# Will this change to a Trainium2 kernel pass its check?

The kernel runs 3 model parts in a row (mamba780, stable3, mt5d) on the 8 cores of one Trainium2 chip. It is written with Tile and Bass and kept as a source tree under src/, which a build step joins into one file. The check builds it, runs it in the instruction-level simulator with the race detector on, and compares the outputs with a reference. The source before the change passes.

## The change

~~~diff
--- a/src/common/arena.py
+++ b/src/common/arena.py
@@ -4,7 +4,7 @@
 KB = 1024
 BANK = 2 * KB
 LIMIT = 212_800
-SIZES = {"keys": 60 * KB, "vals": 60 * KB + 128, "proj": 37 * KB + 512, "inbox": 32_960, "fixed": 18 * KB}
+SIZES = {"keys": 60 * KB, "vals": 60 * KB + 128, "proj": 37 * KB + 512, "inbox": 25 * KB, "fixed": 20 * KB}
 REGIONS = {name: sum(list(SIZES.values())[:i]) for i, name in enumerate(SIZES)}
 assert sum(SIZES.values()) <= LIMIT
 FRAMES = {
@@ -24,6 +24,7 @@
     "stable.tail": ("keys", 48_640),
     "mt5.weights": ("keys", 0),
     "outbox": ("keys", 51_200),
+    "mt5.memory": ("keys", 53_760),
     "mt5.work": ("vals", 0),
 }
 class Frame:
--- a/src/common/banks.py
+++ b/src/common/banks.py
@@ -5,8 +5,8 @@
     "link": (1,), "val": (0,), "mix": (2,), "part": (0, 1, 5, 7), "squares": (3,), "y0": (2,),
     "turn": (6, 7, 3, 4), "s_hT": (0, 5, 1), "project": (2,), "windows": (3, 4, 7, 6), "scores": (5, 0, 1),
     "by_sequence": (3,), "spread": (0, 7, 5), "values": (4, 2), "y1_a": (1,), "y1_r": (7,), "y1_rows": (7,),
-    "gains": (5,), "memT": (5, 6), "mem_keys": (5, 6), "mem_values": (5, 6), "mem_turn": (1,), "stats": (0,),
-    "a_qkv": (1, 2, 3), "a_score": (1, 2), "a_turn": (0,), "mixed": (4, 7), "mixed_turn": (3,), "back": (3, 4),
+    "gains": (5,), "memT": (5, 6), "mem_keys": (5, 6), "mem_values": (5, 6), "mem_turn": (1,), "stats": (0, 5),
+    "a_qkv": (1, 2, 3), "a_score": (1, 2), "a_turn": (0,), "mixed": (4,), "back": (3, 4),
     "c_q": (5,), "c_score": (1, 6), "c_turn": (5, 0), "gate_up": (1, 2), "down": (2,),
 }
 
--- a/src/common/softmax.py
+++ b/src/common/softmax.py
@@ -6,12 +6,15 @@
         self.top, self.low, self.total, self.inv = (frame.tile(f"{name}_{t}", [rows, groups], F4) for t in ("top", "low", "total", "inv"))
         self.prob = frame.tile(name + "_prob", [rows, groups, n], BF)
     def peak(self, g, score):
+        self.k.nc.vector.tensor_reduce(self.top[:, g : g + 1], score, AX.X, OP.max)
+    def lower(self, g):
         one = slice(g, g + 1)
-        self.k.nc.vector.tensor_reduce(self.top[:, one], score, AX.X, OP.max)
         self.k.nc.vector.tensor_scalar(self.low[:, one], self.top[:, one], self.minus, None, OP.mult)
     def exp(self, g, score):
         one = slice(g, g + 1)
         self.k.nc.scalar.activation(self.prob[:, g, :], score, FN.Exp, bias=self.low[:, one], scale=self.scale, accum_out=self.total[:, one])
-    def invert(self):
-        self.k.nc.vector.reciprocal(self.inv[:], self.total[:])
+    def norm(self, g):
+        one = slice(g, g + 1)
+        self.k.nc.vector.reciprocal(self.inv[:, one], self.total[:, one])
+        self.k.nc.vector.tensor_scalar(self.prob[:, g, :], self.prob[:, g, :], self.inv[:, one], None, OP.mult)
 
--- a/src/main.py
+++ b/src/main.py
@@ -4,7 +4,7 @@
 ALL = ("core_a", "core_b", "hbm")
 BY_COLUMN = ("mamba780_w_z", "mamba780_w_dt", "stable3_w_q", "stable3_w_k", "stable3_w_v", "mt5d_w_gate", "mt5d_w_up")
 BY_ENTRY = ("mamba780_dt_bias", "mamba780_a_log", "mamba780_skip", "mamba780_g_o")
-BY_ROW = ("mamba780_w_o", "mt5d_mem")
+BY_ROW = ("mamba780_w_o",)
 BY_HEAD = ("stable3_k_past", "stable3_v_past")
 def input_shard_spec():
     spec = {name: (None, ALL) for name in BY_COLUMN}
--- a/src/mamba780/load.py
+++ b/src/mamba780/load.py
@@ -10,9 +10,8 @@
     act.dma_start(out=m.g_a[:], in_=ins["mamba780_g_a"].rearrange("(p j) -> p j", j=KT))
     act.dma_start(out=m.w_dt[:], in_=ins["mamba780_w_dt"].rearrange("(p j) n -> p j n", j=KT))
     state = ins["mamba780_w_u"].rearrange("(p j) n -> p j n", j=KT)[:, 0:FIRST_ROWS, WIDE:]
+    m.dt_bias, m.a_log = (row_to_all(k, m.work, n, ins["mamba780_" + n], BF, queue=act) for n in ("dt_bias", "a_log"))
     act.dma_start(out=m.w_state[0][:], in_=state)
-    m.mem = m.work.tile("mem", list(ins["mt5d_mem"].shape), BF)
-    act.dma_start(out=m.mem[:], in_=ins["mt5d_mem"][:, :])
 def load_weights(k, m):
     ins = k.ins
     wu = ins["mamba780_w_u"].rearrange("(p j) n -> p j n", j=KT)
@@ -25,13 +24,11 @@
         (m.w_o, pieces(m.w_o[:], ins["mamba780_w_o"].rearrange("(c p) n -> p c n", p=P), 1)),
     )
 def load_small(k, m):
-    act, pool, ins, w = k.nc.scalar, k.nc.gpsimd, k.ins, m.work
+    act, ins, w = k.nc.scalar, k.ins, m.work
     m.taps_own = w.tile("taps_own", [TAPS, OWN], BF)
     m.taps_state = w.tile("taps_state", [TAPS, NU * P - OWN], BF)
     act.dma_start(out=m.taps_state[:], in_=ins["mamba780_taps"][:, WIDE:])
     m.g_o = w.tile("g_o", [NCH, P], BF)
     act.dma_start(out=m.g_o[:], in_=ins["mamba780_g_o"].rearrange("(c p) -> c p", p=P))
-    m.a_log = row_to_all(k, w, "a_log", ins["mamba780_a_log"], BF)
-    m.dt_bias = row_to_all(k, w, "dt_bias", ins["mamba780_dt_bias"], BF)
-    m.skip = row_to_all(k, w, "skip", ins["mamba780_skip"], BF)
+    m.skip = row_to_all(k, w, "skip", ins["mamba780_skip"], BF, queue=act)
 
--- a/src/mt5d/attend.py
+++ b/src/mt5d/attend.py
@@ -3,7 +3,7 @@
 from src.common.softmax import Softmax
 from src.common.types import BF, F4, FN, OP, P
 from src.mt5d.config import B, HE, MEM, NK, NM, OWN_HEADS, SCALE
-from src.mt5d.norm import column, stats
+from src.mt5d.norm import HALVES, Stats
 HEADS = [slice(h * HE, (h + 1) * HE) for h in range(OWN_HEADS)]
 def project_back(k, d, name, every, w_o, x):
     nc, w = k.nc, d.work
@@ -25,70 +25,80 @@
 def mask(k, d):
     k.nc.gpsimd.memset(d.mask[:], 0.0)
     select(k.nc, d.mask[:], OP.is_ge, MASKED, 1, -1)
-def weigh_values(k, d, soft, pT, v, msg, name):
-    nc = k.nc
-    banks = [k.bank("mixed", [B, HE], F4, h) for h in range(OWN_HEADS)]
+def weigh_values(k, pT, v, msg):
+    ps = k.bank("mixed", [P, B], F4)
     for h, part in enumerate(HEADS):
-        chain(nc, banks[h][:], ((p, v[c][:, part]) for c, p in enumerate(pT[h])))
-    soft.invert()
-    mix = d.work.tile(name + "_mix", [B, P], BF)
-    for h, part in enumerate(HEADS):
-        nc.vector.tensor_scalar(mix[:, part], banks[h][:], soft.inv[:, h : h + 1], None, OP.mult)
-    back = k.bank("mixed_turn", [P, B], BF)
-    flip(k, back[:], mix[:])
-    nc.vector.tensor_copy(msg[:], back[:])
+        chain(k.nc, ps[part, :], ((v[c][:, part], p) for c, p in enumerate(pT[h])))
+    k.nc.vector.tensor_copy(msg[:], ps[:])
 def self_attend(k, d, x, msg, gap):
     nc, w = k.nc, d.work
     xg, sq = w.tile("a_xg", [P, NK, B], BF), w.tile("a_sq", [P, NK, B], BF)
-    nc.vector.tensor_tensor(xg[:], x, d.gain[:, 0:NK].unsqueeze(2).to_broadcast([P, NK, B]), OP.mult)
-    nc.scalar.activation(sq[:], x, FN.Square)
     qps, kps, vps = k.bank("a_qkv", [P, B], F4, 0), k.bank("a_qkv", [P, B], F4, 1), k.bank("a_qkv", [B, P], F4, 2)
-    rstd = stats(k, d, "a", sq)
+    row, col = Stats(k, d, "a", sq), Stats(k, d, "a_col", sq, column=True)
+    for half, part in enumerate(HALVES):
+        nc.scalar.activation(sq[:, part, :], x[:, part, :], FN.Square)
+        gain = d.gain[:, 0:NK][:, part].unsqueeze(2).to_broadcast([P, NK // 2, B])
+        nc.vector.tensor_tensor(xg[:, part, :], x[:, part, :], gain, OP.mult)
+        row.add(half)
+    rstd = row.rstd()
     chain(nc, qps[:], ((d.w_q[:, j, :], xg[:, j, :]) for j in range(NK)))
     chain(nc, kps[:], ((d.w_k[:, j, :], xg[:, j, :]) for j in range(NK)))
-    chain(nc, vps[:], ((xg[:, j, :], d.w_v[:, j, :]) for j in range(NK)))
-    rcol = column(k, d, "a", sq)
+    value = [(xg[:, j, :], d.w_v[:, j, :]) for j in range(NK)]
+    chain(nc, vps[:], value[HALVES[0]], last=False)
     qT, kT, v = w.tile("a_q", [P, B], BF), w.tile("a_k", [P, B], BF), w.tile("a_v", [B, P], BF)
     nc.vector.tensor_tensor(qT[:], qps[:], rstd[:], OP.mult)
     nc.vector.tensor_tensor(kT[:], kps[:], rstd[:], OP.mult)
     score = w.tile("a_score", [B, OWN_HEADS, B], F4)
     soft = Softmax(k, w, "a", B, OWN_HEADS, B, 1.0)
+    banks = [k.bank("a_score", [B, B], F4, h) for h in range(OWN_HEADS)]
     for h, part in enumerate(HEADS):
-        ps = k.bank("a_score", [B, B], F4, h)
-        nc.tensor.matmul(ps[:], lhsT=qT[part, :], rhs=kT[part, :], start=True, stop=True)
-        nc.vector.scalar_tensor_tensor(score[:, h, :], ps[:], SCALE, d.mask[:], OP.mult, OP.add)
+        nc.tensor.matmul(banks[h][:], lhsT=qT[part, :], rhs=kT[part, :], start=True, stop=True)
+    chain(nc, vps[:], value[HALVES[1]], first=False)
+    for half in range(2):
+        col.add(half)
+    rcol = col.rstd()
+    for h in range(OWN_HEADS):
+        nc.vector.scalar_tensor_tensor(score[:, h, :], banks[h][:], SCALE, d.mask[:], OP.mult, OP.add)
         soft.peak(h, score[:, h, :])
+        soft.lower(h)
         soft.exp(h, score[:, h, :])
     nc.vector.tensor_scalar(v[:], vps[:], rcol[:], None, OP.mult)
     gap()
     pps, pT = k.bank("a_turn", [B, OWN_HEADS, B], BF), w.tile("a_pT", [B, OWN_HEADS, B], BF)
     for h in range(OWN_HEADS):
+        soft.norm(h)
         flip(k, pps[:, h, :], soft.prob[:, h, :])
     nc.scalar.copy(pT[:], pps[:])
-    weigh_values(k, d, soft, [[pT[:, h, :]] for h in range(OWN_HEADS)], [v[:]], msg, "a")
+    weigh_values(k, [[pT[:, h, :]] for h in range(OWN_HEADS)], [v[:]], msg)
 def cross_attend(k, d, xb, sq, msg, between):
     nc, w = k.nc, d.work
-    qps = k.bank("c_q", [P, B], F4)
-    chain(nc, qps[:], ((d.w_cq[:, j, :], xb[:, j, :]) for j in range(NK)))
+    qps, col = k.bank("c_q", [P, B], F4), Stats(k, d, "c_col", sq, column=True)
+    for half, part in enumerate(HALVES):
+        chain(nc, qps[:], ((d.w_cq[:, j, :], xb[:, j, :]) for j in range(NK)[part]), first=half == 0, last=half == 1)
+        col.add(half)
     qT = w.tile("c_q", [P, B], BF)
     nc.vector.tensor_copy(qT[:], qps[:])
-    rcol = column(k, d, "c", sq)
+    rcol = col.rstd()
     plus, minus = w.tile("c_plus", [B, 1], F4), w.tile("c_minus", [B, 1], F4)
-    nc.vector.tensor_scalar(minus[:], rcol[:], -SCALE, None, OP.mult)
-    nc.vector.tensor_scalar(plus[:], rcol[:], SCALE, None, OP.mult)
     soft = Softmax(k, w, "c", B, OWN_HEADS, MEM, (plus, minus))
     for h, part in enumerate(HEADS):
         ps = k.bank("c_score", [B, MEM], F4, h)
         for at, n in ((0, 512), (512, MEM - 512)):
             nc.tensor.matmul(ps[:, at : at + n], lhsT=qT[part, :], rhs=d.kT[part, at : at + n], start=True, stop=True)
         soft.peak(h, ps[:])
+        if h == 0:
+            nc.vector.tensor_scalar(minus[:], rcol[:], -SCALE, None, OP.mult)
+            nc.vector.tensor_scalar(plus[:], rcol[:], SCALE, None, OP.mult)
+        soft.lower(h)
         soft.exp(h, ps[:])
-    between()
     pT = w.tile("c_pT", [P, OWN_HEADS, NM, B], BF)
     for h in range(OWN_HEADS):
+        soft.norm(h)
+        if h == 0:
+            between()
         pps = k.bank("c_turn", [P, NM, B], BF, h)
         for c in range(NM):
             flip(k, pps[:, c, :], soft.prob[:, h, c * P : (c + 1) * P])
-        nc.vector.tensor_copy(pT[:, h, :, :], pps[:])
-    weigh_values(k, d, soft, [[pT[:, h, c, :] for c in range(NM)] for h in range(OWN_HEADS)], [d.v[:, c, :] for c in range(NM)], msg, "c")
+        (nc.vector.tensor_copy if h else nc.scalar.copy)(pT[:, h, :, :], pps[:])
+    weigh_values(k, [[pT[:, h, c, :] for c in range(NM)] for h in range(OWN_HEADS)], [d.v[:, c, :] for c in range(NM)], msg)
 
--- a/src/mt5d/config.py
+++ b/src/mt5d/config.py
@@ -5,7 +5,6 @@
 HEAD_CORES = 6
 MEM = 640
 NM = MEM // 128
-OWN_MEM = MEM // 8
 HID = 2048
 OWN_HID = HID // 8
 NH = OWN_HID // 128
--- a/src/mt5d/ffn.py
+++ b/src/mt5d/ffn.py
@@ -2,21 +2,24 @@
 from src.common.pe import chain
 from src.common.types import BF, CORES, F4, FN, OP, P
 from src.mt5d.config import B, GELU_A, GELU_B, NH, NK
-from src.mt5d.norm import stats
+from src.mt5d.norm import HALVES, Stats
 def hidden(k, d, xb, sq, msg, between):
     nc, w = k.nc, d.work
     wide = [P, NH, B]
     xg = w.tile("f_xg", [P, NK, B], BF)
-    for part in (slice(0, 3), slice(3, NK)):
-        gain = d.gain[:, 2 * NK : 3 * NK][:, part].unsqueeze(2).to_broadcast([P, 3, B])
+    ps, stats = [k.bank("gate_up", wide, F4, i) for i in range(2)], Stats(k, d, "m", sq)
+    for t in ps:
+        nc.tensor.matmul(t[:].rearrange("p c b -> p (c b)"), lhsT=k.consts.ident[:], rhs=k.consts.zero[:, 0 : NH * B], start=True, stop=False)
+    for half, part in enumerate(HALVES):
+        gain = d.gain[:, 2 * NK : 3 * NK][:, part].unsqueeze(2).to_broadcast([P, NK // 2, B])
         nc.vector.tensor_tensor(xg[:, part, :], xb[:, part, :], gain, OP.mult)
-    ps = [k.bank("gate_up", wide, F4, i) for i in range(2)]
-    for i, wt in enumerate((d.w_gate, d.w_up)):
-        for c in range(NH):
-            chain(nc, ps[i][:, c, :], ((wt[:, j, c * P : (c + 1) * P], xg[:, j, :]) for j in range(NK)))
-        if i == 0:
-            rstd = stats(k, d, "m", sq)
+        stats.add(half)
+        if half == 1:
+            rstd = stats.rstd()
             between()
+        for i, wt in enumerate((d.w_gate, d.w_up)):
+            for c in range(NH):
+                chain(nc, ps[i][:, c, :], ((wt[:, j, c * P : (c + 1) * P], xg[:, j, :]) for j in range(NK)[part]), first=False, last=half == 1 and c == NH - 1)
     rows = rstd[:].unsqueeze(1).to_broadcast(wide)
     g, u, a, t = (w.tile("f_" + n, wide, F4) for n in "guat")
     nc.vector.tensor_tensor(g[:], ps[0][:], rows, OP.mult)
--- a/src/mt5d/memory.py
+++ b/src/mt5d/memory.py
@@ -1,21 +1,23 @@
 from src.common.pe import chain, flip
-from src.common.types import BF, CORES, F4, P
-from src.mt5d.config import NK, NM, OWN_MEM
-CUT = 6
-def share(k, mem, msg):
-    ps = k.bank("memT", [P, NK, OWN_MEM], BF)
+from src.common.types import BF, F4, P
+from src.mt5d.config import MEM, NK, NM
+BANKS = ((0, 512), (512, MEM - 512))
+def turn(k, d):
     for j in range(NK):
-        flip(k, ps[:, j, :], mem[:, j * P : (j + 1) * P])
-    k.nc.scalar.copy(msg[:], ps[:])
-def project(k, memT, w, out, bank):
-    for i, (a, b) in enumerate(((0, CUT), (CUT, CORES))):
-        ps = k.bank(bank, [P, b - a, OWN_MEM], F4, i)
-        chain(k.nc, ps[:], ((w[:, j, :], memT[:, a:b, j, :]) for j in range(NK)))
-        k.nc.vector.tensor_copy(out[:, a * OWN_MEM : b * OWN_MEM], ps[:].rearrange("p r n -> p (r n)"))
-def keys(k, d, memT):
-    project(k, memT, d.w_ck, d.kT, "mem_keys")
-def values(k, d, memT):
-    project(k, memT, d.w_cv, d.vT, "mem_values")
+        ps = k.bank("memT", [P, NM, P], BF, j)
+        for c in range(NM):
+            flip(k, ps[:, c, :], d.mem[:, c, j * P : (j + 1) * P])
+        (k.nc.vector.tensor_copy if j % 2 else k.nc.scalar.copy)(d.memT[:, j, :], ps[:].rearrange("p c n -> p (c n)"))
+def project(k, d, w, out, stage, banks=(0, 1)):
+    for i in banks:
+        at, n = BANKS[i]
+        ps = k.bank(stage, [P, n], F4, i)
+        chain(k.nc, ps[:], ((w[:, j, :], d.memT[:, j, at : at + n]) for j in range(NK)))
+        k.nc.vector.tensor_copy(out[:, at : at + n], ps[:])
+def keys(k, d, banks):
+    project(k, d, d.w_ck, d.kT, "mem_keys", banks)
+def values(k, d):
+    project(k, d, d.w_cv, d.vT, "mem_values")
     ps = k.bank("mem_turn", [P, NM, P], BF)
     for c in range(NM):
         flip(k, ps[:, c, :], d.vT[:, c * P : (c + 1) * P])
--- a/src/mt5d/norm.py
+++ b/src/mt5d/norm.py
@@ -1,17 +1,16 @@
 from src.common.norms import rsqrt_mean
 from src.common.pe import chain
-from src.common.types import F4, FN, P
+from src.common.types import F4, P
 from src.mt5d.config import B, D, EPS, NK
-def squares(k, sq, x):
-    for g in range(2):
-        part = slice(3 * g, 3 * g + 3)
-        k.nc.scalar.activation(sq[:, part, :], x[:, part, :], FN.Square)
-def stats(k, d, name, sq):
-    ps = k.bank("stats", [P, B], F4)
-    chain(k.nc, ps[:], ((k.consts.ones[:], sq[:, j, :]) for j in range(NK)))
-    return rsqrt_mean(k, d.work, name, ps[:], D, EPS)
-def column(k, d, name, sq):
-    ps = k.bank("stats", [B, 1], F4)
-    chain(k.nc, ps[:], ((sq[:, j, :], k.consts.ones[:, 0:1]) for j in range(NK)))
-    return rsqrt_mean(k, d.work, name + "_col", ps[:], D, EPS)
+HALVES = (slice(0, NK // 2), slice(NK // 2, NK))
+class Stats:
+    def __init__(self, k, d, name, sq, column=False):
+        self.k, self.d, self.name, self.sq, self.column = k, d, name, sq, column
+        self.ps = k.bank("stats", [B, 1] if column else [P, B], F4, column)
+    def add(self, half):
+        ones, blocks = self.k.consts.ones, range(NK)[HALVES[half]]
+        pairs = [(self.sq[:, j, :], ones[:, 0:1]) if self.column else (ones[:], self.sq[:, j, :]) for j in blocks]
+        chain(self.k.nc, self.ps[:], pairs, first=half == 0, last=half == 1)
+    def rstd(self):
+        return rsqrt_mean(self.k, self.d.work, self.name, self.ps[:], D, EPS)
 
--- a/src/mt5d/plan.py
+++ b/src/mt5d/plan.py
@@ -10,9 +10,11 @@
     d.w_o, d.w_co = (f.tile("d_w_" + n, [P, NK, D], BF) for n in ("o", "co"))
     d.w_gate, d.w_up = (f.tile("d_w_" + n, [P, NK, OWN_HID], BF) for n in ("gate", "up"))
     d.w_down = f.tile("d_w_down", [P, HID // P, P], BF)
-    d.tiles = {n: getattr(d, n) for n in ("w_ck", "w_cv", "w_q", "w_k", "w_v", "w_cq", "w_o", "w_co", "w_gate", "w_up", "w_down")}
+    d.mem = f.tile("d_mem", [P, NM, D], BF)
+    d.tiles = {n: getattr(d, n) for n in ("mem", "w_ck", "w_cv", "w_q", "w_k", "w_v", "w_cq", "w_o", "w_co", "w_gate", "w_up", "w_down")}
     d.kT, d.vT = (f.tile(n, [P, MEM], BF) for n in ("d_kT", "d_vT"))
     d.v = f.tile("d_v", [P, NM, P], BF)
+    d.memT = k.arena.frame("mt5.memory").tile("d_memT", [P, NK, MEM], BF)
     return d
 def plan_work(k, d):
     d.work = k.arena.frame("mt5.work")
--- a/src/schedule.py
+++ b/src/schedule.py
@@ -28,10 +28,9 @@
     "cross": ((P, dc.B), BF, False),
     "hidden": ((P, dc.NH * dc.B), BF, False),
     "y2": ((dc.B, P), BF, False),
-    "memT": ((P, dc.NK, dc.OWN_MEM), BF, False),
 }
 def run(k, stack):
-    k.x = x = Exchange(k, stack, MESSAGES, ("mix", "y0", "memT"))
+    k.x = x = Exchange(k, stack, MESSAGES, ("mix", "y0"))
     stack.enter_context(k.tc.manual_schedule(engines={ENG.PE, ENG.DVE, ENG.Activation, ENG.SP}))
     m, s = m_plan(k), s_plan.plan(k)
     switch(k, LOGS)
@@ -46,7 +45,6 @@
     s_norm.weights(k, s)
     soft.masks(k, s)
     mamba(k, m, x)
-    memory.share(k, m.mem, x.mine["memT"])
     s_plan.plan_cache(k, s)
     s_load.load_keys(k, s, 0, 8)
     s_load.load_weights(k, s, (1, 2))
@@ -113,7 +111,7 @@
         values.values(k, s, i, x.mine[f"heads{i}"])
         x.gather(f"heads{i}")
     k.stream.hold(x.ready(f"heads{i}"))
-    k.stream.load(*d_load.parts(k, d, "w_q", "w_k", "w_v", "w_ck"))
+    k.stream.load(*d_load.parts(k, d, "mem", "w_q", "w_k", "w_v", "w_ck"))
     return d
 def decoder(k, s, d, x):
     d_load.load_small(k, d)
@@ -126,29 +124,31 @@
         s_out.out_a(k, s, i, got)
     k.nc.vector.tensor_copy(x.mine["y1a"][:], s.a_ps[:])
     y1 = x.gather("y1a")
-    memT = x.gather("memT")
+    memory.turn(k, d)
     every = s_out.join(k, d.work, heads, x.cc.last_trigger)
     k.stream.hold(x.mark("y1a"))
-    k.stream.load(*d_load.parts(k, d, "w_cv", "w_o", "w_cq"))
+    k.stream.load(*d_load.parts(k, d, "w_o", "w_cv", "w_cq"))
     x0 = y1[:, 0 : dc.NK, :]
-    attend.self_attend(k, d, x0, x.mine["self"], lambda: memory.keys(k, d, memT))
+    attend.self_attend(k, d, x0, x.mine["self"], lambda: memory.keys(k, d, (1,)))
     mixed = x.gather("self")
-    k.stream.hold(x.mark("self"))
+    k.stream.hold(x.ready("self"))
     k.stream.load(*d_load.parts(k, d, "w_co"), *s_load.parts_out(k, s, 0), *d_load.parts(k, d, "w_gate", "w_up"))
-    memory.values(k, d, memT)
+    memory.keys(k, d, (0,))
+    memory.values(k, d)
     d_load.fold(k, d, 1, (d.w_cq,))
     x1, x1b, sq, keep = attend.project_back(k, d, "a", mixed, d.w_o, x0)
     attend.cross_attend(k, d, x1b, sq, x.mine["cross"], keep)
     mixed = x.gather("cross")
-    s_out.out_r(k, s, every, 0)
-    k.stream.hold(x.mark("cross"))
-    k.stream.load(*d_load.parts(k, d, "w_down"), *s_load.parts_out(k, s, 1))
+    warm(k, 8)
+    k.stream.hold(x.ready("cross"))
+    k.stream.load(*s_load.parts_out(k, s, 1), *d_load.parts(k, d, "w_down"))
     x2, x2b, sq, keep = attend.project_back(k, d, "c", mixed, d.w_co, x1)
     ffn.hidden(k, d, x2b, sq, x.mine["hidden"], lambda: switch(k, TANH))
     hid = x.gather("hidden")
     keep()
     ffn.residual(k, d, x2)
-    s_out.out_r(k, s, every, 1)
+    for half in range(2):
+        s_out.out_r(k, s, every, half)
     k.nc.scalar.copy(x.mine["y1r"][:], s.r_ps[:])
     seen = x.mark("hidden")
     s_norm.store(k, s, seen)
~~~

## Review

The change moves arena sizes, adds the frame mt5.memory at keys 53760, splits norm statistics and drops the shared memT exchange. Where does each frame start in its region, and how does a frame place tiles and check its end?

~~~text
$ cat -n src/common/arena.py | sed -n '1,48p'
1	from math import prod
2	from src.common.banks import PLAN
3	from src.common.types import SIZE
4	KB = 1024
5	BANK = 2 * KB
6	LIMIT = 212_800
7	SIZES = {"keys": 60 * KB, "vals": 60 * KB + 128, "proj": 37 * KB + 512, "inbox": 32_960, "fixed": 18 * KB}
8	REGIONS = {name: sum(list(SIZES.values())[:i]) for i, name in enumerate(SIZES)}
9	assert sum(SIZES.values()) <= LIMIT
10	FRAMES = {
11	    "fixed": ("fixed", 0),
12	    "inbox": ("inbox", 0),
13	    "mamba.front": ("keys", 0),
14	    "mamba.back": ("vals", 0),
15	    "stable.weights": ("proj", 0),
16	    "stable.keys": ("keys", 0),
17	    "stable.early": ("vals", 53_760),
18	    "stable.spent": ("inbox", 0),
19	    "stable.scores": ("proj", 0),
20	    "stable.vals": ("vals", 0),
21	    "stable.w_oR": ("proj", 25_600),
22	    "stable.w_oA": ("proj", 12_800),
23	    "stable.probs": ("proj", 6_144),
24	    "stable.tail": ("keys", 48_640),
25	    "mt5.weights": ("keys", 0),
26	    "outbox": ("keys", 51_200),
27	    "mt5.work": ("vals", 0),
28	}
29	class Frame:
30	    def __init__(self, arena, name, skip):
31	        self.arena, self.name = arena, name
32	        region, first = FRAMES[name]
33	        self.base, self.size = REGIONS[region], SIZES[region]
34	        self.top = first + skip
35	    def tile(self, name, shape, dtype):
36	        at = self.top
37	        self.top += -(-prod(shape[1:]) * SIZE[dtype] // 32) * 32
38	        assert self.top <= self.size, f"frame {self.name}: {name} ends at {self.top} of {self.size}"
39	        return self.arena.sbuf.tile(shape, dtype, name=name, offset=self.base + at)
40	class Arena:
41	    def __init__(self, tc, stack):
42	        self.sbuf = stack.enter_context(tc.sbuf_pool(name="arena", bufs=1))
43	        self.psum = stack.enter_context(tc.psum_pool(name="banks", bufs=1))
44	    def frame(self, name, skip=0):
45	        return Frame(self, name, skip)
46	    def bank(self, stage, shape, dtype, n=0):
47	        number = PLAN[stage][n % len(PLAN[stage])]
48	        return self.psum.tile(shape, dtype, name=f"ps_{stage}", offset=number * BANK)
~~~

src/schedule.py is the place where the phases are ordered. In which order do its phases run, and where does the dropped memT message stand?

~~~text
$ cat -n src/schedule.py | sed -n '1,80p'
1	from src.common.consts import Consts
2	from src.common.exchange import Exchange
3	from src.common.pe import warm
4	from src.common.tables import LOGS, TANH, switch
5	from src.common.types import BF, CORES, ENG, F4, P
6	from src.mamba780 import config as mc
7	from src.mamba780 import conv, decay, mix, norm, out, project, small
8	from src.mamba780 import load as m_load
9	from src.mamba780.plan import plan as m_plan
10	from src.mt5d import attend, ffn, memory
11	from src.mt5d import config as dc
12	from src.mt5d import load as d_load
13	from src.mt5d import plan as d_plan
14	from src.stable3 import config as sc
15	from src.stable3 import keys, scores, soft, values
16	from src.stable3 import load as s_load
17	from src.stable3 import norm as s_norm
18	from src.stable3 import out as s_out
19	from src.stable3 import plan as s_plan
20	from src.stable3 import project as s_project
21	MESSAGES = {
22	    "mix": ((mc.T, CORES, mc.MIX), F4, True),
23	    "y0": ((mc.T, mc.MSG), F4, False),
24	    **{f"heads{i}": ((sc.E, sc.OWN_HEADS, sc.TWO * (b - a)), BF, False) for i, (a, b) in enumerate(sc.PARTS)},
25	    "y1a": ((P, sc.B), BF, False),
26	    "y1r": ((sc.B, sc.COLS_R), BF, False),
27	    "self": ((P, dc.B), BF, False),
28	    "cross": ((P, dc.B), BF, False),
29	    "hidden": ((P, dc.NH * dc.B), BF, False),
30	    "y2": ((dc.B, P), BF, False),
31	    "memT": ((P, dc.NK, dc.OWN_MEM), BF, False),
32	}
33	def run(k, stack):
34	    k.x = x = Exchange(k, stack, MESSAGES, ("mix", "y0", "memT"))
35	    stack.enter_context(k.tc.manual_schedule(engines={ENG.PE, ENG.DVE, ENG.Activation, ENG.SP}))
36	    m, s = m_plan(k), s_plan.plan(k)
37	    switch(k, LOGS)
38	    scores.prepare(k, s)
39	    m_load.load_first(k, m)
40	    m_load.load_small(k, m)
41	    m_load.load_weights(k, m)
42	    s_load.load_weights(k, s, (0,))
43	    k.consts = Consts(k)
44	    decay.triangles(k, m)
45	    s_load.load_small(k, s)
46	    s_norm.weights(k, s)
47	    soft.masks(k, s)
48	    mamba(k, m, x)
49	    memory.share(k, m.mem, x.mine["memT"])
50	    s_plan.plan_cache(k, s)
51	    s_load.load_keys(k, s, 0, 8)
52	    s_load.load_weights(k, s, (1, 2))
53	    keys.turn(k, s, range(2))
54	    out.out(k, m, x.got["mix"], x.mine["y0"])
55	    y0 = x.gather("y0")
56	    s_plan.plan_vals(k, s, 7)
57	    s_load.load_vals(k, s, 0)
58	    keys.turn(k, s, range(2, 8))
59	    warm(k, 6)
60	    d = stable(k, s, x, y0)
61	    decoder(k, s, d, x)
62	    x.finish()
63	def mamba(k, m, x):
64	    warm(k, 8)
65	    norm.norm(k, m)
66	    project.project_dt(k, m)
67	    small.columns(k, m)
68	    decay.steps_begin(k, m)
69	    k.nc.vector.memset(m.uT[:, :, 0 : mc.TAPS - 1], 0.0)
70	    small.diagonals(k, m, (0, 1, 2))
71	    project.project_u(k, m, (0, 1, 2), k.nc.vector.tensor_copy)
72	    small.diagonals(k, m, (3, 4))
73	    decay.steps_end(k, m)
74	    project.project_u(k, m, (3, 4), k.nc.scalar.copy)
75	    conv.conv(k, m, (0, 1, 2))
76	    conv.conv(k, m, (3, 4))
77	    decay.fade(k, m)
78	    small.diagonal_skip(k, m)
79	    mix.values(k, m)
80	    mix.link(k, m)
~~~

memory.turn runs right after the y1a gather, and mt5.memory begins 2560 bytes above the outbox frame in the same region. Which messages get outbox tiles?

~~~text
$ cat -n src/common/exchange.py | sed -n '1,43p'
1	from concourse import mybir
2	from src.common.types import CORES
3	BEHIND = mybir.DependencyInfo(mybir.DependencyClass.NoSync, mybir.DependencyReason.DATA)
4	GROUP = [list(range(CORES))]
5	class Exchange:
6	    def __init__(self, k, stack, shapes, early):
7	        inbox = k.arena.frame("inbox")
8	        self.k, self.shapes, self.mine = k, shapes, {}
9	        self.open(k.fixed, early)
10	        self.got = {n: inbox.tile("in_" + n, list(s) if trade else [s[0], CORES, *s[1:]], d) for n, (s, d, trade) in shapes.items()}
11	        self.cc = stack.enter_context(k.tc.collective(replica_groups=GROUP, shared_outs=[t[:] for t in self.got.values()], sems=len(shapes) + 1))
12	        *sems, self.local = self.cc.sems
13	        self.sem = dict(zip(shapes, sems))
14	        self.sent = 0
15	    def open(self, frame, names=None):
16	        for n, (shape, dtype, _) in self.shapes.items():
17	            if n in (names or set(self.shapes) - set(self.mine)):
18	                self.mine[n] = frame.tile("out_" + n, list(shape), dtype)
19	    def _send(self, name, behind=None, **pattern):
20	        mine, got = self.mine[name], self.got[name]
21	        n = self.cc.remote_dma_broadcast_einops(got[:], mine[:], remote_sem=self.sem[name], local_sem=self.local, **pattern)
22	        if behind is not None:
23	            self.k.tc.add_manual_dep(self.cc.last_trigger.ins, behind.ins.name, BEHIND, reason="no transfer beside a more urgent one")
24	        self.sent += self.k.nc.gpsimd.remote_dma_broadcast_local_sem_inc
25	        self.cc.wait_inc(self.sem[name], n, acquire=[got[:]])
26	        return got
27	    def gather(self, name, behind=None):
28	        free = " ".join("abcd"[: len(self.mine[name].shape) - 1])
29	        return self._send(name, behind, repeat=f"R p {free} -> S p R {free}")
30	    def trade(self, name):
31	        free = " ".join("abcd"[: len(self.mine[name].shape) - 2])
32	        return self._send(name, rearrange=f"R p S {free} -> S p R {free}")
33	    def mark(self, name):
34	        return self._touch("seen_" + name, self.got[name])
35	    def ready(self, name):
36	        return self._touch("sent_" + name, self.mine[name])
37	    def _touch(self, name, tile):
38	        dims = "abcd"[: len(tile.shape) - 1]
39	        one = tile[(slice(None),) + (slice(0, 1),) * len(dims)].rearrange(f"p {' '.join(dims)} -> p ({' '.join(dims)})")
40	        spot = self.k.fixed.tile(name, [tile.shape[0], 1], tile.dtype)
41	        return self.k.nc.gpsimd.tensor_copy(spot[:], one)
42	    def finish(self):
43	        self.cc.wait_inc(self.local, self.sent, acquire_for_writing=[t[:] for t in self.mine.values()], block_collective=True)
~~~

Arena frames assert only the end of a region, so overlaps between frames are left to the pool. The change adds a d_mem tile of 7680 bytes to the frame mt5.weights. What are the sizes and the order of the tiles in that frame?

~~~text
$ cat -n src/mt5d/plan.py | sed -n '1,19p'
1	from src.common.types import BF, F4, P
2	from src.mt5d.config import B, D, HEAD_CORES, HID, MEM, NK, NM, OWN_HID
3	class Decoder:
4	    pass
5	def plan(k):
6	    d = Decoder()
7	    d.mine = k.pid % HEAD_CORES
8	    f = k.arena.frame("mt5.weights")
9	    d.w_ck, d.w_cv, d.w_q, d.w_k, d.w_v, d.w_cq = (f.tile("d_w_" + n, [P, NK, P], BF) for n in ("ck", "cv", "q", "k", "v", "cq"))
10	    d.w_o, d.w_co = (f.tile("d_w_" + n, [P, NK, D], BF) for n in ("o", "co"))
11	    d.w_gate, d.w_up = (f.tile("d_w_" + n, [P, NK, OWN_HID], BF) for n in ("gate", "up"))
12	    d.w_down = f.tile("d_w_down", [P, HID // P, P], BF)
13	    d.tiles = {n: getattr(d, n) for n in ("w_ck", "w_cv", "w_q", "w_k", "w_v", "w_cq", "w_o", "w_co", "w_gate", "w_up", "w_down")}
14	    d.kT, d.vT = (f.tile(n, [P, MEM], BF) for n in ("d_kT", "d_vT"))
15	    d.v = f.tile("d_v", [P, NM, P], BF)
16	    return d
17	def plan_work(k, d):
18	    d.work = k.arena.frame("mt5.work")
19	    d.mask = d.work.tile("a_mask", [B, B], F4)
~~~

The offsets of the weights need the constants of the decoder. Which values do B, D, NK, OWN_HID and the others have?

~~~text
$ cat -n src/mt5d/config.py | sed -n '1,14p'
1	B = 96
2	D = 768
3	NK = D // 128
4	HE, OWN_HEADS = 64, 2
5	HEAD_CORES = 6
6	MEM = 640
7	NM = MEM // 128
8	OWN_MEM = MEM // 8
9	HID = 2048
10	OWN_HID = HID // 8
11	NH = OWN_HID // 128
12	SCALE = 0.125
13	EPS = 1e-6
14	GELU_A, GELU_B = 0.7978845608028654, 0.044715
~~~

The arena hands every tile an explicit offset in a pool with bufs=1. Which page of the documentation describes tile release, explicit offsets and tiles that still have uses when an overlapping tile is allocated?

~~~text
$ grep -rnE 'overlap|offset=|released?\b|deadlock' docs
(library or docs, not printed)
~~~

The grep over docs pointed to docs/trainium-docs/programming-models/02-tile.md, lines 48 to 61, on hand-placed tiles, which are allowed to overlap. What happens when an older tile is used after a newer overlapping tile was written?

~~~text
$ cat -n docs/trainium-docs/programming-models/02-tile.md | sed -n '44,72p'
(library or docs, not printed)
~~~

The configuration gave B=96, NK=6, MEM=640, OWN_HID=256, HID=2048. Outbox sizes also depend on the stable constants. Which values do PARTS, E, TWO, COLS_A and COLS_R have?

~~~text
$ cat -n src/stable3/config.py | sed -n '1,22p'
1	B = 96
2	FIRST = 32
3	D = 2560
4	HEADS, OWN_HEADS, E = 32, 4, 80
5	OWN = OWN_HEADS * E
6	SCALE = 0.111803399
7	EPS = 1e-6
8	TURN = 10
9	NA, NB = 8, 4
10	START_B, START_C = 1024, 1536
11	SHI, SLO = 32, 4
12	PAIRS = B // 2
13	BLOCKS = 5
14	UNITS = 2 * SLO
15	PAD = 128
16	VHI, VLO, TWO = 16, 8, 2
17	G = B // TWO
18	COLS_A, COLS_R, START_R = 128, 192, 1024
19	BEYOND = 64
20	G_PIECES = ((0, 8), (8, 24), (24, 48))
21	KEY_CHUNK, VAL_CHUNK = 12, 6
22	PARTS = ((0, 40), (40, 48))
~~~

The change puts the column statistics in bank 5 (stats, n=1), where c_q lies too, and cross_attend interleaves both. In which order did the old cross_attend use the c_q bank and the column statistics?

~~~text
$ cat -n src/mt5d/attend.py | sed -n '61,93p'
61	        soft.exp(h, score[:, h, :])
62	    nc.vector.tensor_scalar(v[:], vps[:], rcol[:], None, OP.mult)
63	    gap()
64	    pps, pT = k.bank("a_turn", [B, OWN_HEADS, B], BF), w.tile("a_pT", [B, OWN_HEADS, B], BF)
65	    for h in range(OWN_HEADS):
66	        flip(k, pps[:, h, :], soft.prob[:, h, :])
67	    nc.scalar.copy(pT[:], pps[:])
68	    weigh_values(k, d, soft, [[pT[:, h, :]] for h in range(OWN_HEADS)], [v[:]], msg, "a")
69	def cross_attend(k, d, xb, sq, msg, between):
70	    nc, w = k.nc, d.work
71	    qps = k.bank("c_q", [P, B], F4)
72	    chain(nc, qps[:], ((d.w_cq[:, j, :], xb[:, j, :]) for j in range(NK)))
73	    qT = w.tile("c_q", [P, B], BF)
74	    nc.vector.tensor_copy(qT[:], qps[:])
75	    rcol = column(k, d, "c", sq)
76	    plus, minus = w.tile("c_plus", [B, 1], F4), w.tile("c_minus", [B, 1], F4)
77	    nc.vector.tensor_scalar(minus[:], rcol[:], -SCALE, None, OP.mult)
78	    nc.vector.tensor_scalar(plus[:], rcol[:], SCALE, None, OP.mult)
79	    soft = Softmax(k, w, "c", B, OWN_HEADS, MEM, (plus, minus))
80	    for h, part in enumerate(HEADS):
81	        ps = k.bank("c_score", [B, MEM], F4, h)
82	        for at, n in ((0, 512), (512, MEM - 512)):
83	            nc.tensor.matmul(ps[:, at : at + n], lhsT=qT[part, :], rhs=d.kT[part, at : at + n], start=True, stop=True)
84	        soft.peak(h, ps[:])
85	        soft.exp(h, ps[:])
86	    between()
87	    pT = w.tile("c_pT", [P, OWN_HEADS, NM, B], BF)
88	    for h in range(OWN_HEADS):
89	        pps = k.bank("c_turn", [P, NM, B], BF, h)
90	        for c in range(NM):
91	            flip(k, pps[:, c, :], soft.prob[:, h, c * P : (c + 1) * P])
92	        nc.vector.tensor_copy(pT[:, h, :, :], pps[:])
93	    weigh_values(k, d, soft, [[pT[:, h, c, :] for c in range(NM)] for h in range(OWN_HEADS)], [d.v[:, c, :] for c in range(NM)], msg, "c")
~~~

The grep and 02-tile.md showed that a tile's first write waits for the last use of earlier tiles on its bytes. Bank 5 then matters only if k.bank passes its index on and PE keeps program order. What do the sources show for k.bank, and for calls on stats?

~~~text
$ grep -rnE 'def bank|\.bank = |bank=|def row_to_all|queue|manual_schedule|k\.bank\("(stats|c_q|mem|mixed|gains)|class Kern|self\.arena' src
src/schedule.py:35:    stack.enter_context(k.tc.manual_schedule(engines={ENG.PE, ENG.DVE, ENG.Activation, ENG.SP}))
src/common/kern.py:3:class Kern:
src/common/kern.py:6:        self.arena = Arena(tc, stack)
src/common/kern.py:9:        self.fixed = self.arena.frame("fixed")
src/common/kern.py:10:    def bank(self, stage, shape, dtype, n=0):
src/common/kern.py:11:        return self.arena.bank(stage, shape, dtype, n)
src/common/arena.py:31:        self.arena, self.name = arena, name
src/common/arena.py:39:        return self.arena.sbuf.tile(shape, dtype, name=name, offset=self.base + at)
src/common/arena.py:46:    def bank(self, stage, shape, dtype, n=0):
src/common/bcast.py:1:def row_to_all(k, frame, name, dram, dtype, rows=128, queue=None):
src/common/bcast.py:4:    (queue or k.nc.gpsimd).dma_start(out=out[:], in_=dram[:].unsqueeze(0).to_broadcast([rows, n]))
src/mt5d/norm.py:10:    ps = k.bank("stats", [P, B], F4)
src/mt5d/norm.py:14:    ps = k.bank("stats", [B, 1], F4)
src/mt5d/memory.py:6:    ps = k.bank("memT", [P, NK, OWN_MEM], BF)
src/mt5d/memory.py:19:    ps = k.bank("mem_turn", [P, NM, P], BF)
src/mt5d/attend.py:30:    banks = [k.bank("mixed", [B, HE], F4, h) for h in range(OWN_HEADS)]
src/mt5d/attend.py:37:    back = k.bank("mixed_turn", [P, B], BF)
src/mt5d/attend.py:71:    qps = k.bank("c_q", [P, B], F4)
src/mt5d/load.py:19:    ps = k.bank("gains", [P, 3 * NK], BF)
~~~

The run enters manual_schedule for PE, DVE, Activation and SP at line 35 of src/schedule.py. Which pages say how that order treats an instruction which waits for a later one on its engine?

~~~text
$ grep -rnE 'manual_schedule|Deadlock detected' docs/trainium-docs/programming-models
(library or docs, not printed)
~~~

The sources showed that k.bank forwards n, so stats n=1 is bank 5. The grep in programming-models/02-tile.md pointed to lines 184 to 206. What exactly happens in a written order that cannot run?

~~~text
$ cat -n docs/trainium-docs/programming-models/02-tile.md | sed -n '182,212p'
(library or docs, not printed)
~~~

The pages said that a written order whose PE instruction needs a slot which only a later PE instruction frees stops the compile. Message sizes are worked out in step 5 of the verdict. Does the build of the changed kernel stop on the bank 5 cycle in cross_attend?

## Verdict

1. Bank 5, the weightiest risk. The change sets stats to (0, 5); Stats with column=True passes n=1, and k.bank (kern.py 10-11, arena.py 46-48) yields bank 5. c_q is bank 5 too.
2. Before, cross_attend (attend.py 71-75) finished the c_q chain, copied it to qT, and took the column sum in bank 0.
3. Now PE writes the first half of c_q, then col.add(0), then the second half. The first write of col must wait for the last use of qps, the DVE copy to qT. That copy needs the second half, which stands behind col.add(0) on PE. schedule.py 35 fixes the PE order, so the waits form a cycle and the build should refuse it.
4. In self_attend the banks of a_qkv are 1, 2, 3, of the row sum 0 and of the column sum 5.
5. keys region: mt5.weights ends at 49408. Outbox messages take 192+640+128+384+192+192+384+256 = 2368, ending at 53568, below d_memT at 53760, which ends at 61440.
6. Open: the full size of the fixed and mt5.work frames, and the stream holds. Each is likely harmless and weighs less than step 3.

Forecast: deadlock.

## The check

~~~text
tile_stack_mamba780_stable3_mt5d.py: 42 modules, 1414 lines
E   concourse.bass_interp.DeadlockException: Deadlock detected!
E   Tile ps_stats_2644 (needed by I-2648, InstMatmult from src/common/pe.py:5) is waiting for a slot of tag 'offset=10240 bytes=2048 bufs=1 align_bytes=32' of pool 'banks' (bufs=1); all of that tag's slots are held by ps_c_q_2643.
E   If the tiles on a line above must be live at the same time, raise bufs= for their tag or give some of them another tag.
E   If tiles on the same bytes must be live at the same time, give one of them other bytes, for example with offset= or a larger ring window.
Core 0 deadlocked waiting for tile slot ps_stats_2644 (space=PSUM, bytes=262144, tag=Some("offset=10240 bytes=2048 bufs=1 align_bytes=32_banks_98")) in I-2648
(cores stuck: [0]; every core's waits and its program are in check.log)
1 failed
~~~

## Finding the cause

The check confirmed the bank 5 cycle: ps_stats_2644 waits for the slot at offset 10240, which ps_c_q_2643 holds. The patch puts c_q into bank 0, whose later tenant in cross_attend is c_turn of head 1. Does the kernel then build, run and match the reference?

The build stops because ps_stats_2644 needs the slot at offset 10240, which is 5 times the 2048 bytes of a bank and is held by ps_c_q_2643. The change set "stats" to (0, 5) in src/common/banks.py, and Stats passes column as index, so the column sum of cross_attend lies in bank 5, where c_q lies as well. cross_attend now writes the first half of the c_q chain, then col.add(0), then the second half. The first write of the column tile waits for the copy of qps to qT; this copy needs the second half, which PE has to issue after col.add(0) under manual_schedule (src/schedule.py line 34). The old code closed the c_q chain and copied it before column statistics in bank 0.

~~~diff
--- a/src/common/banks.py
+++ b/src/common/banks.py
@@ -7,6 +7,6 @@
     "by_sequence": (3,), "spread": (0, 7, 5), "values": (4, 2), "y1_a": (1,), "y1_r": (7,), "y1_rows": (7,),
     "gains": (5,), "memT": (5, 6), "mem_keys": (5, 6), "mem_values": (5, 6), "mem_turn": (1,), "stats": (0, 5),
     "a_qkv": (1, 2, 3), "a_score": (1, 2), "a_turn": (0,), "mixed": (4,), "back": (3, 4),
-    "c_q": (5,), "c_score": (1, 6), "c_turn": (5, 0), "gate_up": (1, 2), "down": (2,),
+    "c_q": (0,), "c_score": (1, 6), "c_turn": (5, 0), "gate_up": (1, 2), "down": (2,),
 }
 
~~~

The build likely gets past cross_attend, as c_q in bank 0 and the column sum in bank 5 are disjoint, the back banks 3 and 4 and the score banks 1, 2, 6 and 7 stay apart, and c_turn of head 1 takes bank 0 after the copy to qT. The check likely passes.

~~~text
tile_stack_mamba780_stable3_mt5d.py: 42 modules, 1414 lines
Relative error of output 0 in the simulator: 4.151e-03
Relative error of output 1 in the simulator: 5.145e-03
Relative error of output 2 in the simulator: 7.862e-03
1 passed
~~~

## Why

In src/common/banks.py the change set "stats" to (0, 5), so the column sum of cross_attend took bank 5, where "c_q" already lay. In src/mt5d/attend.py, PE then had to issue col.add(0) between the two halves of the c_q chain. The first write of the column tile waited for the slot held by qps, whose copy to qT needed the second half, written later on PE under manual_schedule (src/schedule.py line 34). Tile's scheduler stopped the build: ps_stats_2644 waited for the slot at offset 10240, held by ps_c_q_2643. Moving only "c_q" to bank 0 made the check pass.

In these runs, interleaving the c_q chain with the column sum failed while both tiles shared bank 5 and held with c_q in bank 0; the source before the change used separate banks and finished the chain first.

Read before the verdict: src/common/arena.py:1-48, src/schedule.py:1-80, src/common/exchange.py:1-43, src/mt5d/plan.py:1-19, src/mt5d/config.py:1-14, docs/trainium-docs/programming-models/02-tile.md:44-72, src/stable3/config.py:1-22, src/mt5d/attend.py:61-93, docs/trainium-docs/programming-models/02-tile.md:182-212.
